# Will this change to a Trainium2 kernel pass its check?

The kernel runs 3 model parts in a row (wan, longf, mobilellm) on the 8 cores of one Trainium2 chip. It is written with Tile and Bass and kept as a source tree under src/, which a build step joins into one file. The check builds it, runs it in the instruction-level simulator with the race detector on, and compares the outputs with a reference. The source before the change passes.

## The change

~~~diff
--- a/src/schedule.py
+++ b/src/schedule.py
@@ -14,7 +14,7 @@
 from src.wan import weights as w_weights
 from src.wan.tokens import own, rows_of
 FIRST, LAST = w_plan.STAGES[0], m_plan.STAGES[-1]
-GROUPS_OF_LOADS = ("load_a", "load_c0", "load_x0", "load_x1", "load_x2", "load_b", "load_c", "load_d", "load_e", "load_f", "load_g", "load_h", "load_i", "load_j", "load_k", "load_l")
+GROUPS_OF_LOADS = ("load_a", "load_c0", *(f"load_x{i}" for i in range(4)), "load_b", "load_c", "load_d", "load_e", "load_f", "load_g", "load_h", "load_i", "load_j", "load_k", "load_l")
 def begin(kit):
     sync, act = (kit.nc.sync, kit.pid_sp), (kit.nc.scalar, kit.pid_act)
     with section(kit, "loads") as s:
@@ -23,6 +23,9 @@
         s.prefetch(1, kit.nc.scalar)
         s.prefetch(1, kit.nc.sync)
         norm.load(kit, s, 1, act, sync)
+        norm.load(kit, s, 2, act, sync)
+        mod.load_vectors(kit, s, kit.nc.sync)
+        consts.load_halves(kit, s, kit.nc.sync)
 def late_loads(kit):
     with section(kit, "late loads") as s:
         s.load("load_e", kit.sb["x_own"], own(kit.sb["x_own"], kit.ins["wan_x"], kit.pid_sp))
@@ -39,8 +42,8 @@
         w_bias.load_late(kit, s, kit.nc.sync)
     w_attention.run(kit)
     late_loads(kit)
-    mod.gates(kit)
     cross.run(kit)
+    mod.spread(kit)
     cross_output.run(kit)
     with section(kit, "longf loads") as s:
         w_bias.load_down(kit, s)
--- a/src/wan/memkv.py
+++ b/src/wan/memkv.py
@@ -2,7 +2,7 @@
 from src.wan import config as C
 from src.wan.bias import bias_row
 def feature_major(kit):
-    return kit.sb["x_half0"][:, 0, :].rearrange("p (k f) -> p k f", f=128)
+    return kit.sb["x_tile0"][:].rearrange("p (k f) -> p k f", f=128)
 def project(kit, s, name, psum):
     mem_t = feature_major(kit)
     bias_row(kit, psum, f"b_{name}")
@@ -25,7 +25,7 @@
         s.act.did(nc.scalar.activation(feature_major(kit)[:, 4 * q:4 * q + 4, :], kit.bank16(4 + q)[:, 0:512].rearrange("p (a b) -> p a b", a=4), ACT.Copy))
         s.touch(s.act, 4 + q)
     s.finish(s.pe, sb["mem"], sb["ident"])
-    s.finish(s.act, sb["x_half0"])
+    s.finish(s.act, sb["x_tile0"])
 def keys(kit, s, psum):
     nc, sb = kit.nc, kit.sb
     project(kit, s, "ck", psum)
--- a/src/wan/mod.py
+++ b/src/wan/mod.py
@@ -87,28 +87,37 @@
             s.finish(s.dve, sb["mod_b"], sb["mod_b_row"])
             s.finish(s.pe, sb["cond"], sb["ident_f"])
 def sums(kit, s):
-    nc, sb, psum = kit.nc, kit.sb, kit.bank(0)[:, 0:48]
+    nc, sb, psum, dve = kit.nc, kit.sb, kit.bank(0)[:, 0:48], s.dve
     for i in range(2):
         add_up(kit, s, sb["mod_b_rows"][:, i, :], psum[:, 24 * i:24 * i + 24])
-    s.dve.after(s.pe)
+    dve.after(s.pe)
     order = lambda x, names: x.rearrange(f"p ({names} b) -> p t i b", t=2, i=2)
-    n = s.dve.did(nc.vector.tensor_tensor(
+    dve.did(nc.vector.tensor_tensor(
         out=order(sb["mod"][:, 24:72], "t i"), in0=order(psum, "i t"), in1=order(sb["vecs"][:, 24:72], "t i"), op=ALU.add))
+    dve.after(dve)
+    n = dve.did(nc.vector.tensor_copy(sb["gate_cols"][:], sb["mod"][:, 24:36]))
+    dve.did(nc.vector.tensor_scalar(out=sb["mod"][:, 48:60], in0=sb["mod"][:, 48:60], scalar1=1.0, scalar2=None, op0=ALU.add))
     s.finish(s.pe, sb["halves"], sb["mod_b_rows"])
+    s.finish(dve, sb["mod"], sb["vecs"])
     return n
-def gates(kit):
+def gates(kit, s, ready):
+    nc, sb, (pe, act) = kit.nc, kit.sb, (s.pe, s.act)
+    pe.after(s.dve, ready)
+    for b in range(12):
+        out = kit.bank(b // 4)[:, b % 4 * 128:b % 4 * 128 + 128]
+        last = nc.tensor.matmul(out, lhsT=sb["gate_cols"][:, b:b + 1].to_broadcast([128, 128]), rhs=sb["ident"][:], start=True, stop=True)
+    act.after(pe, pe.did(last))
+    for c in range(3):
+        act.did(nc.scalar.activation(sb["gate2"][:, c * 512:c * 512 + 512], kit.bank(c), ACT.Copy))
+    n, rows = act.n, kit.bank(3)[0:12, 0:128]
+    act.after(pe, pe.did(nc.tensor.transpose(rows, sb["mod"][:, 60:72], sb["ident_f"][:])))
+    act.did(nc.scalar.activation(sb["gate_rows"][:], rows, ACT.Copy))
+    s.finish(act, sb["gate_rows"], sb["gate2"])
+    s.finish(pe, sb["mod"], sb["gate_cols"], sb["ident_f"])
+    return n
+def spread(kit):
     nc, sb = kit.nc, kit.sb
-    with section(kit, "wan gates") as s:
-        pe, dve, psum = s.pe, s.dve, kit.bank(1)[0:12, 0:256]
-        pe.after(dve, sums(kit, s))
-        for a, at in enumerate((24, 60)):
-            last = nc.tensor.transpose(psum[:, 128 * a:128 * a + 128], sb["mod"][:, at:at + 12], sb["ident_f"][:])
-        s.finish(dve, sb["gate_rows"], kit.ps[0], n=empty_rows(kit, dve, sb["gate_rows"][:], psum, (pe, pe.did(last))))
-        dve.did(nc.vector.tensor_scalar(out=sb["mod"][:, 48:60], in0=sb["mod"][:, 48:60], scalar1=1.0, scalar2=None, op0=ALU.add))
-        s.finish(dve, sb["mod"], sb["vecs"])
-        s.finish(pe, sb["mod"], sb["ident_f"])
-    line = nc.dram_tensor("wan_gates", [2, C.D], BF)
-    nc.sync.dma_start(out=line[:, :].rearrange("a (b f) -> b a f", f=128), in_=sb["gate_rows"][:])
-    for a, name in enumerate(("gate2", "gate5")):
-        nc.sync.dma_start(out=sb[name][:], in_=line[a, :].partition_broadcast(128))
+    line = nc.dram_tensor("wan_gate", [1, C.D], BF)
+    nc.sync.dma_start(out=line[0, :].rearrange("(b f) -> b f", f=128), in_=sb["gate_rows"][:])
+    nc.sync.dma_start(out=sb["gate5"][:], in_=line[0, :].partition_broadcast(128))
 
--- a/src/wan/norm.py
+++ b/src/wan/norm.py
@@ -5,20 +5,19 @@
 from src.common.warm import warm
 from src.wan import bias, config as C, mod
 from src.wan.tokens import half
-def load(kit, s, i, *queues, count=1):
-    x = kit.sb[f"x_half{i // 2}"]
+def load(kit, s, i, *queues):
+    x = kit.sb[f"x_tile{i}"]
     for j, (engine, pid) in enumerate(queues):
-        parts = half(x[:, i % 2:i % 2 + count, :], kit.ins["wan_x"], pid % 2, i, count)
-        s.load(f"load_x{i}", x, parts[j::len(queues)], engine)
+        s.load(f"load_x{i}", x, half(x[:].unsqueeze(1), kit.ins["wan_x"], pid % 2, i, 1)[j::len(queues)], engine)
 def load_rope(kit, s, engine, pid):
     for name in ("cos", "sin"):
         s.load("load_d", kit.sb[name], half(kit.sb[name], kit.ins[f"wan_{name}"], pid % 2, 0, 4), engine)
 def tile(kit, i):
-    return kit.sb[f"x_half{i // 2}"][:, i % 2, :]
+    return kit.sb[f"x_tile{i}"][:]
 class Measure:
     def __init__(self, kit, s):
         self.kit, self.s, self.roots = kit, s, {}
-        self.st = [kit.sb[f"ln_stat{i // 2}"][:, 21 * (i % 2):21 * (i % 2) + 21] for i in range(C.TILES)]
+        self.st = [kit.sb[f"ln_stat{i}"][:] for i in range(C.TILES)]
     def look(self, i):
         for c in range(3):
             stats(self.s, tile(self.kit, i), self.st[i], c, 3)
@@ -39,22 +38,20 @@
             nc.scalar.preload_act_table_set(EXP_SET)
             rows = mod.first(kit, s)
             s.sp.after(s.act, rows)
-            load(kit, s, 2, (nc.sync, kit.pid_sp), (nc.scalar, kit.pid_act), count=2)
-            mod.load_vectors(kit, s, nc.sync)
-            consts.load_halves(kit, s, nc.sync)
+            load(kit, s, 3, (nc.sync, kit.pid_sp), (nc.scalar, kit.pid_act))
             bias.load(kit, s)
             s.prefetch(2)
             for i in range(2):
                 x.root(i, x.look(i))
                 x.divide(i)
-            s.arrived(s.pe, "load_a")
             mod.vectors(kit, s)
             bias.load_gains(kit, s)
             load_rope(kit, s, nc.sync, kit.pid_sp)
             s.load("load_b", sb["mem"], [(sb["mem"][:], kit.ins["wan_mem"][:, :])])
             consts.load_pick(kit, s, nc.sync, kit.pid_sp)
-            s.finish(s.dve, sb["ln_stat0"], sb["x_half0"])
-            s.finish(s.act, sb["ln_stat0"], sb["eps6"])
+            stats = [sb[f"ln_stat{i}"] for i in range(2)]
+            s.finish(s.dve, *stats, *(sb[f"x_tile{i}"] for i in range(2)))
+            s.finish(s.act, *stats, sb["eps6"])
 class Turned:
     def __init__(self, kit, s):
         self.kit, self.s, self.turned, self.emptied, self.free = kit, s, {}, {}, {}
@@ -93,9 +90,10 @@
         self.s.pe.after(*self.emptied[b, k])
     def finish(self):
         s, sb = self.s, self.kit.sb
-        s.finish(s.pe, sb["x_half0"], sb["x_half1"], sb["ident"], sb["ident_f"], sb["halves"], sb["mod_a_rows"], sb["heat"])
-        s.finish(s.dve, sb["mod"], sb["h_t0"], sb["h_t1"], sb["x_half1"], sb["ln_stat1"])
-        s.finish(s.act, sb["mod"], sb["h_t0"], sb["h_t1"], sb["ln_stat1"], sb["eps6"])
+        stats = [sb[f"ln_stat{i}"] for i in (2, 3)]
+        s.finish(s.pe, *(sb[f"x_tile{i}"] for i in range(C.TILES)), sb["ident"], sb["ident_f"], sb["halves"], sb["mod_a_rows"], sb["heat"])
+        s.finish(s.dve, sb["mod"], sb["h_t0"], sb["h_t1"], *(sb[f"x_tile{i}"] for i in (2, 3)), *stats)
+        s.finish(s.act, sb["mod"], sb["h_t0"], sb["h_t1"], *stats, sb["eps6"])
 def rope_tables(kit, s):
     nc, sb = kit.nc, kit.sb
     for a in range(2):
--- a/src/wan/output.py
+++ b/src/wan/output.py
@@ -1,5 +1,5 @@
 from src.common.base import ACT, ALU
-from src.wan import config as C
+from src.wan import config as C, mod
 from src.wan.wide import Wide, blocks, cut, turn
 ORDER = [3 * g + h for h in range(3) for g in range(4)]
 PARTS = ((5, 0, 512), (6, 512, 512), (7, 1024, 256), (4, 1280, 256))
@@ -8,11 +8,15 @@
     return kit.sb[f"mix_all{k % 3}"][:, 2 * (k // 3):2 * (k // 3) + 2, :]
 def run(kit, s, queries):
     nc, sb, (pe, dve, act) = kit.nc, kit.sb, (s.pe, s.dve, s.act)
+    summed = mod.sums(kit, s)
+    w = Wide(kit, s, "o", PARTS, ORDER, lambda k: block(kit, k))
+    w.bias()
+    w.all(0, 2)
+    gated = mod.gates(kit, s, summed)
     s.claim(dve, sb["x1"], sb["x1_b"], sb["q2"], *(sb[f"q2_t{c}"] for c in range(3)))
     s.claim(act, *(sb[f"x1_t{c}"] for c in range(3)), sb["cq"], sb["p2"], sb["p2_t"])
-    w = Wide(kit, s, "o", PARTS, ORDER, lambda k: block(kit, k))
-    w.bias()
-    w.all(0, 8)
+    w.all(2, 8)
+    dve.after(act, gated)
     ends = [w.end(i, 8) for i in range(len(PARTS))]
     w.drop(hold=True)
     s.refill(pe, ends[0])
--- a/src/wan/plan.py
+++ b/src/wan/plan.py
@@ -6,7 +6,7 @@
     ("vec_rows", [93, 128], BF, "w_mod", "w_ln"), ("vecs", [128, 93], F32, "w_mod", "w_up"),
     ("mod_a", [128, 12], F32, "w_mod", "w_ln"), ("mod_a_row", [12, 1, 128], F32, "w_mod", "w_q"), ("mod_a_rows", [96, 1, 128], F32, "w_mod", "w_q"),
     ("mod_b", [128, 24], F32, "w_attn", "w_attn"), ("mod_b_row", [12, 2, 128], F32, "w_attn", "w_mix"), ("mod_b_rows", [96, 2, 128], F32, "w_attn", "w_o"),
-    ("gate_rows", [12, 2, 128], BF, "w_o", "w_cross"),
+    ("gate_rows", [12, 128], BF, "w_o", "w_co"), ("gate_cols", [128, 12], BF, "w_o", "w_o"),
     ("mod", [128, 72], F32, "w_mod", "w_co"),
     ("mem", [128, D], BF, "w_mod", "w_q"), 
     ("mk", [128, G], BF, "w_qkv", "w_qkv"), ("memkv", [128, 6, 128], BF, "w_qkv", "w_o"),
@@ -14,7 +14,7 @@
     ("brow", [128, D], BF, "w_attn", "w_cq"), ("brow_g", [128, 768], BF, "w_mod", "w_qkv"),
     ("g_q", [128, G], BF, "w_mod", "w_qkv"), ("g_k", [128, G], BF, "w_mod", "w_qkv"), ("g_ck", [128, G], BF, "w_mod", "w_qkv"),
     ("g_cq", [128, D], BF, "w_attn", "w_cq"),
-    ("x_half0", [128, 2, D], BF, "w_mod", "w_qkv"), ("x_half1", [128, 2, D], BF, "w_mod", "w_q"), *((f"ln_stat{j}", [128, 42], F32, "w_mod", "w_q") for j in range(2)), *((f"h_t{b}", [128, KT, 256], BF, "w_q", "w_qkv") for b in range(2)),
+    *((f"x_tile{i}", [128, D], BF, "w_mod", "w_q" if i else "w_qkv") for i in range(TILES)), *((f"ln_stat{i}", [128, 21], F32, "w_mod", "w_q") for i in range(TILES)), *((f"h_t{b}", [128, KT, 256], BF, "w_q", "w_qkv") for b in range(2)),
     ("cos", [128, TILES, 64], BF, "w_mod", "w_q"), ("sin", [128, TILES, 64], BF, "w_mod", "w_q"),
     ("cos2", [128, TILES, 64, 2], BF, "w_q", "w_qkv"), ("sin2", [128, TILES, 64, 2], BF, "w_q", "w_qkv"),
     ("raw", [128, 2, G], BF, "w_q", "w_qkv"), ("rope_a", [128, 2, G], BF, "w_q", "w_qkv"), ("rope_b", [128, 2, G], BF, "w_q", "w_qkv"),
@@ -28,7 +28,7 @@
     ("prob_wide", [128, 3, 1024], BF, "w_attn", "w_attn"), ("prob_t_wide", [128, 3, 1024], BF, "w_attn", "w_attn"),
     ("diag", [128, 3, 2, 128], BF, "w_attn", "m_attn"), ("att_stat", [128, 24], F32, "w_attn", "m_attn"),
     *((f"mix{h}", [128, 8, 64], BF, "w_attn", "w_mix") for h in range(3)), *((f"mix_all{h}", [128, 8, 64], BF, "w_attn", "w_o") for h in range(3)),
-    ("x_own", [128, D], BF, "w_attn", "w_o"), ("gate2", [128, D], BF, "w_attn", "w_o"), ("gate5", [128, D], BF, "w_attn", "l_o"),
+    ("x_own", [128, D], BF, "w_attn", "w_o"), ("gate2", [128, D], BF, "w_o", "w_o"), ("gate5", [128, D], BF, "w_co", "l_o"),
     ("x1", [128, D], F32, "w_o", "w_up"), ("b_co", [128, D], BF, "w_attn", "w_o"), ("b_down", [128, D], BF, "w_up", "w_up"), ("x1_b", [128, D], BF, "w_o", "w_o"), *((f"x1_t{c}", [128, 4, 128], BF, "w_o", "w_cq") for c in range(3)),
     ("q2", [128, D], BF, "w_o", "w_cq"), *((f"q2_t{c}", [128, 4, 128], BF, "w_o", "w_cross") for c in range(3)), ("cq", [128, 4], F32, "w_o", "w_cross"),
     ("p2", [128, H, 256], BF, "w_o", "w_cross"), ("p2_t", [128, 2 * H, 128], BF, "w_o", "w_cross"),
--- a/src/wan/qkv.py
+++ b/src/wan/qkv.py
@@ -61,15 +61,16 @@
             pe, act, dve = s.pe, s.act, s.dve
             tables = norm.rope_tables(kit, s)
             s.claim(s.pool, sb["sum_k_row"])
-            ready, seen = tiles.begin(), x.look(2)
+            x.root(2, x.look(2))
+            ready, seen = tiles.begin(), x.look(3)
             act.after(act, ready)
             for k in range(BY_ACT):
                 tiles.modulate(0, k, act)
-            x.root(2, seen)
+                if k == 2:
+                    x.root(3, seen)
             dve.after(act, ready)
             for k in range(BY_ACT, C.KT):
                 tiles.modulate(0, k, dve)
-            x.root(3, x.look(3))
             for i in (2, 3):
                 x.divide(i)
             divided = dve.n
@@ -127,7 +128,7 @@
             rotated_all(kit, s, "g_q")
             s.finish(act, sb["v_own"], sb["rstd"], sb["eps6"])
             s.finish(dve, sb["rstd"], sb["diag_k"], sb["ident"])
-            s.finish(pe, sb["x_half0"], sb["sum_k_rows"], sb["pick_k"], kit.ps[3])
+            s.finish(pe, sb["x_tile0"], sb["sum_k_rows"], sb["pick_k"], kit.ps[3])
 def diagonal(kit, s, out, column):
     return s.dve.did(kit.nc.vector.tensor_scalar(out=out, in0=kit.sb["ident"][:], scalar1=column, scalar2=None, op0=ALU.mult))
 def feature_major(kit, s, which, name, banks, diag, ready=(), free=()):
@@ -183,5 +184,5 @@
             s.touch(act, 7)
             s.finish(act, sb["memkv"], sb["eps6"], rstd)
             s.finish(dve, sb["diag_q"], sb["diag_m"], rstd)
-            s.finish(pe, sb["h_t0"], sb["h_t1"], sb["ones_sq"], sb["brow_g"], sb["x_half0"], sb["rot"], sb["sum_rows"], sb["pick"], sb["ident"], sb["mk"], sb["diag_k"], sb["diag_q"], sb["diag_m"], *kit.ps)
+            s.finish(pe, sb["h_t0"], sb["h_t1"], sb["ones_sq"], sb["brow_g"], sb["x_tile0"], sb["rot"], sb["sum_rows"], sb["pick"], sb["ident"], sb["mk"], sb["diag_k"], sb["diag_q"], sb["diag_m"], *kit.ps)
 
~~~

## Review

The change splits x_half0 and x_half1 into four tiles, moves loads earlier, and reworks the gates in mod.py. Which files does src/ hold, so that the placement, semaphore and queue code can be found?

~~~text
$ wc -l src/*
     1 src/NAME
   206 src/build.py
    58 src/common/arena.py
   163 src/common/attend.py
    30 src/common/base.py
    39 src/common/consts.py
    97 src/common/exchange.py
    87 src/common/lines.py
    17 src/common/norms.py
    55 src/common/stream.py
     3 src/common/warm.py
     7 src/landing.py
    39 src/longf/attend.py
     6 src/longf/config.py
   136 src/longf/down.py
    86 src/longf/enter.py
    28 src/longf/norm.py
    81 src/longf/output.py
    15 src/longf/plan.py
    70 src/longf/project.py
    21 src/longf/up.py
    15 src/longf/weights.py
     7 src/main.py
    51 src/mobilellm/attend.py
     4 src/mobilellm/config.py
    54 src/mobilellm/down.py
    41 src/mobilellm/enter.py
    39 src/mobilellm/hidden.py
    51 src/mobilellm/output.py
    24 src/mobilellm/plan.py
    91 src/mobilellm/project.py
    51 src/mobilellm/up.py
    30 src/mobilellm/weights.py
    96 src/schedule.py
    35 src/wan/attention.py
    24 src/wan/bias.py
    13 src/wan/config.py
   123 src/wan/cross.py
    63 src/wan/cross_output.py
    62 src/wan/down.py
    52 src/wan/memkv.py
   113 src/wan/mod.py
   105 src/wan/norm.py
    52 src/wan/output.py
    40 src/wan/plan.py
   186 src/wan/qkv.py
    57 src/wan/query.py
    20 src/wan/tokens.py
    51 src/wan/up.py
    27 src/wan/weights.py
    37 src/wan/wide.py
  2859 total
~~~

The list of files gave src/common/lines.py as a candidate for the section code. What do after, did, finish, claim, arrived, touch and load do there, and how are counts kept?

~~~text
$ cat -n src/common/lines.py | sed -n '1,80p'
1	from contextlib import contextmanager
2	class Line:
3	    def __init__(self, engine, sem):
4	        self.engine, self.sem, self.n = engine, sem, 0
5	    def did(self, inst, by=1):
6	        inst.then_inc(self.sem, by)
7	        self.n += by
8	        return self.n
9	    def after(self, line, n=None):
10	        self.engine.wait_ge(line.sem, line.n if n is None else n)
11	class Section:
12	    def __init__(self, kit):
13	        nc, sem = kit.nc, kit.sems
14	        self.kit, self.done, self.loaded, self.read, self.groups, self.touched, self.recent = kit, {}, {}, {}, {}, {}, []
15	        self.pe, self.dve, self.act = Line(nc.tensor, sem["pe"]), Line(nc.vector, sem["dve"]), Line(nc.scalar, sem["act"])
16	        self.pool, self.sp = Line(nc.gpsimd, sem["pool"]), Line(nc.sync, sem["sp"])
17	    def finish(self, line, *tensors, n=None):
18	        self.done.setdefault((line.sem, line.n if n is None else n), []).extend(t[:] for t in tensors)
19	    def claim(self, line, *tensors):
20	        line.engine.clobber_nop([line.engine.lower_ap(t[:]) for t in tensors])
21	    def touch(self, line, *banks):
22	        for bank in banks:
23	            self.touched[line.sem, bank // 2] = line.n
24	    def load(self, group, tensor, parts, engine=None, reads=()):
25	        engine = engine or self.kit.nc.sync
26	        sem = self.kit.sems[group]
27	        entry = self.groups.setdefault(group, [sem, 0, []])
28	        for dst, src in parts:
29	            engine.dma_start(out=dst, in_=src).then_inc(sem, 16)
30	            entry[1] += 16
31	        entry[2] += [tensor, *reads]
32	    def arrived(self, line, group):
33	        line.engine.wait_ge(*self.groups[group][:2])
34	    def weights(self, name, line=None):
35	        stream = self.kit.stream
36	        slot = stream.slot(name)
37	        if slot in self.loaded:
38	            (line or self.pe).engine.wait_ge(stream.sems[slot], self.loaded[slot])
39	        return stream.get(name)
40	    def drop(self, name, line=None, n=None, hold=False):
41	        stream, line = self.kit.stream, line or self.pe
42	        self.read[stream.slot(name)] = (line, line.n if n is None else n)
43	        stream.release(name)
44	        if not hold:
45	            self.refill()
46	    def release(self, name):
47	        self.kit.stream.release(name)
48	    def refill(self, line=None, n=None, upto=None, pace=None):
49	        stream = self.kit.stream
50	        if line:
51	            self.sp.after(line, n)
52	        while (slot := stream.free(upto)) is not None:
53	            if slot in self.read:
54	                self.sp.after(*self.read[slot])
55	            if pace and len(self.recent) >= pace:
56	                self.sp.engine.wait_ge(*self.recent[-pace])
57	            self.loaded[slot] = stream.issue(self.loaded.get(slot, 0))
58	            self.recent.append((stream.sems[slot], self.loaded[slot]))
59	    def prefetch(self, count, engine=None):
60	        stream = self.kit.stream
61	        for _ in range(count):
62	            slot = stream.free(None)
63	            self.loaded[slot] = stream.issue(engine=engine)
64	    def keep(self, *names, line=None):
65	        stream, line = self.kit.stream, line or self.pe
66	        for name in names:
67	            self.read[stream.slot(name)] = (line, line.n)
68	    def close(self):
69	        stream = self.kit.stream
70	        for slot, (line, n) in self.read.items():
71	            if slot not in self.loaded:
72	                self.finish(line, stream.slots[slot], n=n)
73	        for (sem, pair), n in self.touched.items():
74	            self.done.setdefault((sem, n), []).append(self.kit.ps[pair][:])
75	        for line in (self.pe, self.dve, self.act, self.pool, self.sp):
76	            if line.n:
77	                self.done.setdefault((line.sem, line.n), [])
78	        for sem, n, tensors in self.groups.values():
79	            self.done.setdefault((sem, n), []).extend(t[:] for t in tensors)
80	        for slot, n in self.loaded.items():
~~~

The lines printed show the line counters, but not how a section ends. How does lines.py hand the done counts over after line 80, and when are semaphores cleared?

~~~text
$ cat -n src/common/lines.py | sed -n '78,87p'
78	        for sem, n, tensors in self.groups.values():
79	            self.done.setdefault((sem, n), []).extend(t[:] for t in tensors)
80	        for slot, n in self.loaded.items():
81	            self.done.setdefault((stream.sems[slot], n), []).append(stream.slots[slot][:])
82	@contextmanager
83	def section(kit, name):
84	    s = Section(kit)
85	    with kit.tc.tile_critical(name=name, done=s.done):
86	        yield s
87	        s.close()
~~~

Lines 82-87 show that a section is one tile_critical whose done map joins (semaphore, count) to tensors; clearing is not visible there. Which lines of docs/ describe tile_critical and its done map?

~~~text
$ grep -rnE 'tile_critical|clobber_nop|done=' docs
(library or docs, not printed)
~~~

The grep pointed to docs/trainium-docs/programming-models/02-tile.md, lines 118 to 180, for sections with done. What rules there govern waits for a listed tensor and waits inside a body?

~~~text
$ cat -n docs/trainium-docs/programming-models/02-tile.md | sed -n '116,186p'
(library or docs, not printed)
~~~

Line 118 of 02-tile.md says that Tile adds no waits between the instructions of a body; line 153 says that with done=, code after the section that depends on how the body used a listed tile is made to wait for the value listed for that tile. Open hazards: the lost load_a wait; PSUM banks 0 to 3 in output. The gates now run inside the output body. What else in src/wan/output.py uses banks 0 to 3, gate2 and the finish lists after w.end?

~~~text
$ cat -n src/wan/output.py | sed -n '1,52p'
1	from src.common.base import ACT, ALU
2	from src.wan import config as C
3	from src.wan.wide import Wide, blocks, cut, turn
4	ORDER = [3 * g + h for h in range(3) for g in range(4)]
5	PARTS = ((5, 0, 512), (6, 512, 512), (7, 1024, 256), (4, 1280, 256))
6	TURNS = (3, 5, 6)
7	def block(kit, k):
8	    return kit.sb[f"mix_all{k % 3}"][:, 2 * (k // 3):2 * (k // 3) + 2, :]
9	def run(kit, s, queries):
10	    nc, sb, (pe, dve, act) = kit.nc, kit.sb, (s.pe, s.dve, s.act)
11	    s.claim(dve, sb["x1"], sb["x1_b"], sb["q2"], *(sb[f"q2_t{c}"] for c in range(3)))
12	    s.claim(act, *(sb[f"x1_t{c}"] for c in range(3)), sb["cq"], sb["p2"], sb["p2_t"])
13	    w = Wide(kit, s, "o", PARTS, ORDER, lambda k: block(kit, k))
14	    w.bias()
15	    w.all(0, 8)
16	    ends = [w.end(i, 8) for i in range(len(PARTS))]
17	    w.drop(hold=True)
18	    s.refill(pe, ends[0])
19	    ready = []
20	    for i, end in enumerate(ends):
21	        cols = w.columns(i)
22	        dve.after(pe, end)
23	        dve.did(nc.vector.tensor_tensor(out=sb["x1"][:, cols], in0=w.psum(i), in1=sb["gate2"][:, cols], op=ALU.mult))
24	        s.touch(dve, PARTS[i][0])
25	        dve.after(dve)
26	        ready.append(dve.did(nc.vector.tensor_tensor(out=sb["x1_b"][:, cols], in0=sb["x1"][:, cols], in1=sb["x_own"][:, cols], op=ALU.add)))
27	    turned = {}
28	    def turned_part(c, k, count, part, last):
29	        p = kit.bank16(TURNS[c])
30	        pe.after(dve, ready[part])
31	        n = turn(kit, s, k, sb["x1_b"], p[:, 128 * (k % 4):], count)
32	        if last:
33	            act.after(pe, n)
34	            turned[c] = act.did(nc.scalar.activation(sb[f"x1_t{c}"][:], blocks(p), ACT.Copy))
35	            s.touch(act, TURNS[c])
36	    turned_part(0, 0, 4, 0, True)
37	    queries.bias()
38	    turned_part(1, 4, 4, 1, True)
39	    pe.after(act, turned[0])
40	    queries.all(0, 2)
41	    turned_part(2, 8, 2, 2, False)
42	    turned_part(2, 10, 2, 3, True)
43	    dve.after(dve)
44	    for c in range(3):
45	        dve.did(nc.vector.tensor_tensor(out=sb["x1"][:, cut(c)], in0=sb["x1"][:, cut(c)], in1=sb["x_own"][:, cut(c)], op=ALU.add))
46	    dve.after(dve)
47	    for c in range(3):
48	        dve.did(nc.vector.tensor_tensor(out=sb["x1"][:, cut(c)], in0=sb["x1"][:, cut(c)], in1=sb["b_co"][:, cut(c)], op=ALU.add))
49	    s.finish(dve, sb["x1"], sb["x_own"], sb["gate2"], sb["b_co"])
50	    s.finish(pe, *(sb[f"mix_all{h}"] for h in range(3)), sb["x1_b"])
51	    s.finish(act, *(sb[f"x1_t{c}"] for c in range(3)))
52	    return turned
~~~

Line 6 of output.py gives TURNS (3, 5, 6), so PE turns x1_b into bank 3 at line 31, while the new gated count stops before the ACT copy of gate_rows from bank 3. The caller of output.run likely lies in cross.py. Does cross.run, in lines 81 to 123, add a PE or DVE wait between them?

~~~text
$ cat -n src/wan/cross.py | sed -n '81,123p'
81	        self.s.finish(dve, sb[f"cmix{g}"])
82	def run(kit):
83	    sb = kit.sb
84	    with section(kit, "wan output and cross-attention") as s:
85	        x, w = Cross(kit, s), query.sums(kit, s)
86	        scored = query.project(kit, s, x, w, output.run(kit, s, w))
87	        co = sums(kit, s)
88	        warm(kit, s, 2, 6)
89	        x.exp(0, *x.topped[:2])
90	        ready = x.diagonals(0)
91	        x.top(2, scored)
92	        s.dve.after(s.dve)
93	        x.topped.append(x.scale(2))
94	        x.exp(1, x.topped[2])
95	        x.turn(0, ready)
96	        warm(kit, s, 5, 4)
97	        x.exp(2, x.topped[3])
98	        ready = x.diagonals(1)
99	        x.values(0)
100	        x.turn(1, ready)
101	        s.pe.after(s.dve, x.mixed[0])
102	        s.pe.after(s.act, x.exped[1])
103	        for j in range(3):
104	            co.step(0, j)
105	        ready = x.diagonals(2)
106	        x.values(1)
107	        s.pe.after(s.act, x.exped[2])
108	        co.step(0, 3)
109	        co.step(1, 0)
110	        co.step(2, 0)
111	        x.turn(2, ready)
112	        co.step(1, 1)
113	        co.step(2, 1)
114	        x.values(2)
115	        s.keep("w_co0", "w_co1")
116	        s.finish(s.dve, sb["stat"], sb["diag4"], sb["cq"])
117	        s.finish(s.act, sb["p2"], sb["p2_t"])
118	        s.finish(s.pe, sb["memkv_all"], sb["p2"], sb["p2_t"], sb["heat"], *(sb[f"q2_t{c}"] for c in range(3)), *(sb[f"cmix{c}"] for c in range(3)), *kit.ps)
119	        s.finish(s.dve, sb["p2_t"], sb["ident"], *(sb[f"q2_t{c}"] for c in range(3)))
120	CO = ((7, 0, 512), (0, 512, 512), (1, 1024, 256), (6, 1280, 256))
121	BEGUN = (4, 2, 2, 0)
122	def sums(kit, s, opened=False):
123	    return Wide(kit, s, "co", CO, list(range(C.KT)), lambda k: kit.sb[f"cmix{k // 4}"][:, k % 4, :], opened)
~~~

The bias and query steps follow the first turn, and their waits are not yet printed. What do lines 1 to 57 of src/wan/query.py run on PE, DVE and ACT, and in which banks?

~~~text
$ cat -n src/wan/query.py | sed -n '1,57p'
1	from src.common.base import ACT, ALU, AX
2	from src.common.norms import rsqrt
3	from src.wan import config as C
4	from src.wan.wide import Wide, blocks, cut, turn
5	TAIL = 6
6	def sums(kit, s):
7	    return Wide(kit, s, "cq", [(c, 512 * c, 512) for c in range(3)], list(range(C.KT)), lambda k: kit.sb[f"x1_t{k // 4}"][:, k % 4, :])
8	def project(kit, s, cross, w, turned):
9	    nc, sb = kit.nc, kit.sb
10	    pe, dve, act = s.pe, s.dve, s.act
11	    total = sb["cq"][:, 3:4]
12	    w.all(2, 4)
13	    pe.after(act, turned[1])
14	    w.all(4, C.KT - TAIL)
15	    pe.after(act, turned[2])
16	    ends = [w.end(c, C.KT - TAIL) for c in range(3)]
17	    w.drop()
18	    ready, squared, topped = [], [], []
19	    for c in range(3):
20	        dve.after(pe, ends[c])
21	        ready.append(dve.did(nc.vector.tensor_tensor(out=sb["q2"][:, cut(c)], in0=kit.bank(c), in1=sb["g_cq"][:, cut(c)], op=ALU.mult)))
22	        act.after(dve, ready[c])
23	        act.after(act)
24	        squared.append(act.did(nc.scalar.activation(sb["square"][:, 0:512], kit.bank(c), ACT.Square, accum_out=sb["cq"][:, c:c + 1])))
25	    turns, scored = [], {}
26	    for c, bank in enumerate((3, 0, 1)):
27	        pe.after(dve, ready[c])
28	        if c:
29	            pe.after(act, squared[bank])
30	        turns.append(turn(kit, s, 4 * c, sb["q2"], kit.bank16(bank)))
31	    def scores(c, bank):
32	        dve.after(pe, turns[c])
33	        pe.after(dve, dve.did(nc.vector.tensor_copy(sb[f"q2_t{c}"][:], blocks(kit.bank16(bank)))))
34	        if c == 2:
35	            pe.after(act, squared[1])
36	        scored[c] = cross.scores(c)
37	    scores(0, 3)
38	    scores(1, 0)
39	    dve.after(act, squared[2])
40	    act.after(dve, dve.did(nc.vector.tensor_reduce(out=total, in_=sb["cq"][:, 0:3], axis=AX.X, op=ALU.add)))
41	    scaled = rsqrt(s, total, total, "eps6", 1.0 / C.D)
42	    cross.top(0, scored[0], 0, 2)
43	    dve.after(act, scaled)
44	    dve.did(nc.vector.tensor_scalar(out=total, in0=total, scalar1=C.SCALE, scalar2=None, op0=ALU.mult))
45	    dve.after(dve)
46	    cross.topped.append(cross.scale(0, 0, 2))
47	    cross.top(0, scored[0], 2, 4)
48	    dve.after(dve)
49	    cross.topped.append(cross.scale(0, 2, 4))
50	    scores(2, 1)
51	    cross.top(1, scored[1])
52	    dve.after(dve)
53	    cross.topped.append(cross.scale(1))
54	    s.finish(dve, sb["g_cq"])
55	    s.finish(act, sb["square"], sb["eps6"])
56	    s.finish(pe, *(sb[f"x1_t{c}"] for c in range(3)), sb["brow"], sb["ones_sq"], sb["q2"])
57	    return scored[2]
~~~

In cross.py and query.py the PE waits on ACT come after the first turn, so bank 3 stays open. Whether the simulator reports an unordered pair that happens far apart in time decides the outcome. Which lines of docs/ describe how the race detector judges order?

~~~text
$ grep -rnE '[Rr]ace detect|happens.before|detect_race|race_detect|vector clock' docs
(library or docs, not printed)
~~~

The bank views were not shown. Do bank, bank16 and pair in src/common/base.py return views of the same PSUM tensor, so that bank(3) and bank16(3) share bytes?

~~~text
$ cat -n src/common/base.py | sed -n '1,30p'
1	from concourse import bass, mybir
2	BF, F32, U8 = mybir.dt.bfloat16, mybir.dt.float32, mybir.dt.uint8
3	ALU, ACT, AX = mybir.AluOpType, mybir.ActivationFunctionType, mybir.AxisListType
4	PE, DVE, SCALAR, POOL, SP = (
5	    mybir.EngineType.PE, mybir.EngineType.DVE, mybir.EngineType.Activation, mybir.EngineType.Pool, mybir.EngineType.SP,
6	)
7	CORES = 8
8	GROUPS = [list(range(CORES))]
9	EXP_SET, RSQRT_SET = "natural_log_exp_and_others", "abs_reciprocal_sqrt_and_small"
10	HEADS_FROM = 2
11	SIZE = {BF: 2, F32: 4, U8: 1}
12	def nbytes(shape, dtype):
13	    n = SIZE[dtype]
14	    for d in shape[1:]:
15	        n *= d
16	    return n
17	class Kit:
18	    def __init__(self, tc, ins, outs):
19	        self.tc, self.nc, self.ins, self.outs = tc, tc.nc, ins, outs
20	        self.sb, self.stream, self.turn, self.collected = None, None, 0, 0
21	    def bank(self, b):
22	        return self.ps[b // 2][:, (b % 2) * 512:(b % 2) * 512 + 512]
23	    def pair(self, p):
24	        return self.ps[p][:, :]
25	    def bank16(self, b):
26	        return self.bank(b).bitcast(BF)
27	def head_group(pid):
28	    return (pid + 6 - HEADS_FROM) % 6
29	def ds(start, size):
30	    return bass.ds(start, size)
~~~

Lines 21 to 26 of base.py confirm that bank(3) and bank16(3) view one PSUM bank. The grep in docs pointed to memories/02-psum.md line 206, where the detector's rule for PSUM goes by bank and quadrant. Where does lib/ raise that conflict?

~~~text
$ grep -rnE 'PsumBankConflict|happens.before|class .*Race' lib/concourse
(library or docs, not printed)
~~~

The grep pointed to lib/concourse/race_detector.pyi lines 41-54 and 112. Does the detector judge two accesses by semaphore order, or by simulated time?

~~~text
$ cat -n lib/concourse/race_detector.pyi | sed -n '36,115p'
(library or docs, not printed)
~~~

The lib/ page showed that two engines conflict on one PSUM bank and quadrant when nothing orders them. Bank 3 is worked through: ACT count after entry is 3 at gated and 4 for the gate_rows copy. Arena placement and the broadcast lhsT stay open. Does the check report bank 3 between ACT and PE?

## Verdict

1. The change moves sums and gates into the output and cross-attention body. By 02-tile.md, Tile adds no waits between instructions of one body; the old gates had a section of their own, with bank 1 for the rows.
2. In gates, ACT copies banks 0 to 2 into gate2 (counts 1 to 3), and n is taken there. PE then transposes mod[:, 60:72] into bank 3, and ACT copies bank 3 to gate_rows (count 4).
3. Run waits dve.after(act, gated), so DVE is ordered after count 3 only. PE waits for DVE (ready[0], output.py line 30) and then turns x1_b into bank16(3), since TURNS[0] is 3. base.py lines 21-26 make this the same bank. The first PE wait on ACT, turned[0] (line 39), comes later.
4. So PE's write and ACT's read of bank 3 have no order. Timing likely keeps them apart, but the detector asks for order.
5. Banks 0 to 2 are closed: queries.bias on PE follows ready[0], which follows gated.
6. The lost load_a wait is closed: load_vectors now stands in the earlier section "loads", and by 02-tile.md, with done=, Tile has an instruction of a body wait for prior work on its operands.
7. Open: arena placement of the split tiles and of gate2 and gate5, the broadcast lhsT, and the SP order around spread. Each weighs less than bank 3.

Forecast: data race.

## The check

~~~text
tile_stack_wan_longf_mobilellm.py: 49 modules, 2718 lines
E   concourse.bass_interp.WorkerRaceCondition: Worker process crashed during simulation: 1 (exit code 1), 2 (exit code 1), 3 (exit code 1), 4 (exit code 1), 5 (exit code 1), 6 (exit code 1), 7 (exit code 1), 8 (exit code 1)
E   Worker 1 raised bass_rust.PsumBankConflict: PSUM bank conflict (core 0): PE WRITE(ps1) and the earlier Activation READ(ps1) both use PSUM bank 3, partitions 0-31, and nothing orders them: the earlier instruction is Activation instruction #92 and engine PE is only synchronized with Activation instructions through #91. Two engines may not access one 2048-byte PSUM bank within the same 32-partition quadrant at the same time, reads included and whether or not their bytes overlap (here partitions 0-11 on Activation and 0-127 on PE): the bank is one single-ported RAM per partition and the hardware does not arbitrate. On trn2 the NEFF runs to completion and NRT reports TRAINIUM_NC_ERROR_TYPE_PSUM_COLLISION (NRT_EXEC_COMPLETED_WITH_ERR, code 1004), a colliding read can return corrupted data and a colliding Activation or DVE write is mostly dropped; measured for every pairing of a PE write, an Activation read or write and a DVE read or write in one block, clean across quadrants and across banks. Order the two with a semaphore wait, or put them on different banks. (neuron-cc's scheduler fe
E   Prior Instruction I-2364 : ACT Activation wait:S[pe]>=125 out=[dt.bfloat16@timed_kernel/gate_rows_280_set:[[128, 12], [1, 128]]] in=[dt.float32@ps1_set+512:[[1024, 12], [1, 128]], 0, 1, 0] func=ActivationFunctionType.Copy  update:S[act]++1 layer=timed_kernel
E   Current Instruction I-2446 :  PE Matmult wait:S[dve]>=156 out=[dt.bfloat16@ps1_set+1024:[[2048, 128], [1, 128]]] in=[dt.bfloat16@timed_kernel/ident_142_set:[[128, 128], [1, 128]], dt.bfloat16@timed_kernel/x1_b_235_set:[[1536, 128], [1, 128]]] start_tensor_calc=True stop_tensor_calc=True is_transpose=True tile_size=(128, 128) tile_position=(0, 0)  layer=timed_kernel
E   Prior READ AP: PhysicalAccessPattern(ap=[[1024, 12], [1, 128]], offset=512, dtype=dt.float32, dynamic_ap_info=None, memref='ps1', memsetref='ps1_set', shape_register=None, bass_ap=None)
E   Current WRITE AP: PhysicalAccessPattern(ap=[[2048, 128], [1, 128]], offset=1024, dtype=dt.bfloat16, dynamic_ap_info=None, memref='ps1', memsetref='ps1_set', shape_register=None, bass_ap=None)
E   Prior Instruction Traceback:
E     File "test_sim_stack_wan_longf_mobilellm.py", line 1161, in test_tile_stack_wan_longf_mobilellm
E       _rtest()
E     File "test_sim_stack_wan_longf_mobilellm.py", line 867, in test_tile_stack_wan_longf_mobilellm
E       _ret = tile_stack_wan_longf_mobilellm_kernel(tc, ins, outs)
E     File "src/main.py:7, in tile_stack_wan_longf_mobilellm_kernel
E       schedule__run(tc, ins, outs)
E     File "src/schedule.py:97, in schedule__run
E       schedule__wan_layer(kit, y0)
E     File "src/schedule.py:45, in schedule__wan_layer
E       wan_cross__run(kit)
E     File "src/wan/cross.py:86, in wan_cross__run
E       scored = wan_query__project(kit, s, x, w, wan_output__run(kit, s, w))
E     File "src/wan/output.py:15, in wan_output__run
E       gated = wan_mod__gates(kit, s, summed)
E     File "src/wan/mod.py:114, in wan_mod__gates
E       act.did(nc.scalar.activation(sb["gate_rows"][:], rows, common_base__ACT.Copy))
E   Current Instruction Traceback:
E     File "test_sim_stack_wan_longf_mobilellm.py", line 1161, in test_tile_stack_wan_longf_mobilellm
E       _rtest()
E     File "test_sim_stack_wan_longf_mobilellm.py", line 867, in test_tile_stack_wan_longf_mobilellm
E       _ret = tile_stack_wan_longf_mobilellm_kernel(tc, ins, outs)
E     File "src/main.py:7, in tile_stack_wan_longf_mobilellm_kernel
E       schedule__run(tc, ins, outs)
E     File "src/schedule.py:97, in schedule__run
E       schedule__wan_layer(kit, y0)
E     File "src/schedule.py:45, in schedule__wan_layer
E       wan_cross__run(kit)
E     File "src/wan/cross.py:86, in wan_cross__run
E       scored = wan_query__project(kit, s, x, w, wan_output__run(kit, s, w))
E     File "src/wan/output.py:40, in wan_output__run
E       turned_part(0, 0, 4, 0, True)
E     File "src/wan/output.py:35, in turned_part
E       n = wan_wide__turn(kit, s, k, sb["x1_b"], p[:, 128 * (k % 4):], count)
E     File "src/wan/wide.py:32, in wan_wide__turn
E       last = kit.nc.tensor.transpose(psum[:, j * 128:(j + 1) * 128], src[:, (k + j) * 128:(k + j + 1) * 128], kit.sb["ident"][:])
E   (The other workers' errors are in this exception's `raised`, and on stderr.)
1 failed
~~~

## Finding the cause

The detector names bank 3, with the ACT read of gates at #92 and PE known to be ordered only through #91. The fix hands out the count after the gate_rows copy. Does the check pass once DVE, and through it PE, waits for that fourth ACT count?

The message names bank 3: PE writes it in turned_part (TURNS[0] is 3), after ACT instruction #92 read it for gate_rows, and PE is ordered with ACT only through #91. In mod.gates, which the change moved into this body, n takes act.n after the three gate2 copies, count 3, and before the gate_rows copy, count 4; n is what gates returns. run waits dve.after(act, gated), and PE waits for DVE's ready[0] before the transpose, so PE inherits count 3. Between the instructions of one body Tile adds no waits. The line of the change that sets it off is "n, rows = act.n, kit.bank(3)[0:12, 0:128]". Returning act.n at the end of gates covers both uses, since ACT completes the gate_rows copy without needing any DVE work after ready.

~~~diff
--- a/src/wan/mod.py
+++ b/src/wan/mod.py
@@ -109,12 +109,12 @@
     act.after(pe, pe.did(last))
     for c in range(3):
         act.did(nc.scalar.activation(sb["gate2"][:, c * 512:c * 512 + 512], kit.bank(c), ACT.Copy))
-    n, rows = act.n, kit.bank(3)[0:12, 0:128]
+    rows = kit.bank(3)[0:12, 0:128]
     act.after(pe, pe.did(nc.tensor.transpose(rows, sb["mod"][:, 60:72], sb["ident_f"][:])))
     act.did(nc.scalar.activation(sb["gate_rows"][:], rows, ACT.Copy))
     s.finish(act, sb["gate_rows"], sb["gate2"])
     s.finish(pe, sb["mod"], sb["gate_cols"], sb["ident_f"])
-    return n
+    return act.n
 def spread(kit):
     nc, sb = kit.nc, kit.sb
     line = nc.dram_tensor("wan_gate", [1, C.D], BF)
~~~

The conflict on bank 3 should go away, because DVE waits for ACT count 4 before x1 and PE follows ready[0]. The kernel likely passes; what remains unseen is code after this point, such as the order of gate5 in spread and the numeric comparison.

~~~text
tile_stack_wan_longf_mobilellm.py: 49 modules, 2718 lines
Relative error of output 0 in the simulator: 2.555e-03
Relative error of output 1 in the simulator: 5.175e-03
Relative error of output 2 in the simulator: 6.220e-03
1 passed
~~~

The fix was run again with one part left out at a time (lines of the changed kernel):
- src/wan/mod.py:112: not needed, the check passes without it.
- src/wan/mod.py:117: needed, the last part left.

What is left of the fix, which passes:

~~~diff
--- a/src/wan/mod.py
+++ b/src/wan/mod.py
@@ -114,7 +114,7 @@
     act.did(nc.scalar.activation(sb["gate_rows"][:], rows, ACT.Copy))
     s.finish(act, sb["gate_rows"], sb["gate2"])
     s.finish(pe, sb["mod"], sb["gate_cols"], sb["ident_f"])
-    return n
+    return act.n
 def spread(kit):
     nc, sb = kit.nc, kit.sb
     line = nc.dram_tensor("wan_gate", [1, C.D], BF)
~~~

## Why

In src/wan/mod.py the changed gates takes n after the three ACT copies into gate2 and before the ACT copy of bank 3 into gate_rows. output.run has DVE wait for that n, and PE's transpose of x1_b into bank 3 waits for DVE's ready[0]; so PE was ordered with ACT only through instruction #91, while the gate_rows read was #92. The check raised PsumBankConflict on bank 3. Returning act.n after that copy, with nothing else altered, let the check pass.

In these runs, PE's reuse of bank 3 failed when the ACT count reaching it through DVE ended before the gate_rows copy and held when it included that copy; the source before the change read its gate rows from bank 1 in a section of its own.

Read before the verdict: src/common/lines.py:1-80, src/common/lines.py:78-87, docs/trainium-docs/programming-models/02-tile.md:116-186, src/wan/output.py:1-52, src/wan/cross.py:81-123, src/wan/query.py:1-57, src/common/base.py:1-30, lib/concourse/race_detector.pyi:36-115.
